# Will this change to a Trainium2 kernel pass its check?

The kernel runs 3 model parts in a row (gptneo, yuan, nllbd) on the 8 cores of one Trainium2 chip. It is written with Tile and Bass and kept as a source tree under src/, which a build step joins into one file. The check builds it, runs it in the instruction-level simulator with the race detector on, and compares the outputs with a reference. The source before the change passes.

## The change

~~~diff
--- a/src/gptneo/weights.py
+++ b/src/gptneo/weights.py
@@ -1,12 +1,15 @@
 from src.common.kinds import P
 from src.gptneo.config import KD, KU, UP_PIECE
-def load_up(env, place):
+AHEAD = 2
+def load_up(env, place, table):
     src, chunks, loads = env.ins["gptneo_w_up"].rearrange("(k p) f -> p k f", p=P), [], []
     for k in range(KD // UP_PIECE):
         tile = place(f"up{k}")
         loads.append((tile, [(tile[:], src[:, k * UP_PIECE : (k + 1) * UP_PIECE, :])]))
         chunks += [tile[:, i, :] for i in range(UP_PIECE)]
-    env.stream.together(loads)
+    env.stream.together(loads[:AHEAD])
+    table.load()
+    env.stream.together(loads[AHEAD:])
     return chunks, [tile for tile, _ in loads]
 def load_down(env, place, side):
     src = env.ins["gptneo_w_down"].rearrange("(c p) d -> p c d", p=P)
--- a/src/nllbd/prepare.py
+++ /dev/null
@@ -1,17 +0,0 @@
-from src.common.project import prepare_lift
-from src.common.kinds import P
-from src.nllbd.config import COLUMNS
-WEIGHTS = {"a": "qkv", "c": "wcq", "m": "up"}
-def weights(tiles, block):
-    tile = tiles[WEIGHTS[block]]
-    if block == "a":
-        return lambda r: tile[:, r, :, :].rearrange("p n c -> p (n c)")
-    return lambda r: tile[:, r, :]
-def run(env, place, tiles, row, block):
-    at, n = COLUMNS[block]
-    gain, bias = f"nllbd_g_{block}", f"nllbd_b_{block}"
-    mean, lift = place(f"mean_{block}"), place(f"bias_{block}")
-    banks = [env.arena.bank(f"nllbd_lift_{block}{i}", 6 + i, [P, n]) for i in range(2)]
-    prepare_lift(env, lambda r: env.vectors.col16(gain, r), lambda r: env.vectors.col16(bias, r), weights(tiles, block), row[:, at : at + n], n, mean[:], lift[:], [b[:] for b in banks])
-    return mean, lift
-
--- a/src/schedule.py
+++ b/src/schedule.py
@@ -37,7 +37,7 @@
     x = s.neo("x")
     env.stream.load(x, (x[:], env.ins["gptneo_x"][:, :]))
     s.tables = Tables(env)
-    ups, downs = neo_weights.load_up(env, s.neo), neo_weights.load_down(env, s.neo, s.tables.second.as_load())
+    ups, downs = neo_weights.load_up(env, s.neo, s.tables.first), neo_weights.load_down(env, s.neo, s.tables.second.as_load())
     env.consts, env.warm = Consts(env), Warm(env)
     pid = env.nc.gpsimd.partition_id()
     xn = neo_norm.scales(env, s.neo, x)
--- a/src/tables.py
+++ b/src/tables.py
@@ -8,5 +8,4 @@
         for block in COLUMNS:
             self.second.add(f"nllbd_g_{block}", f"nllbd_b_{block}", *(f"nllbd_{b}" for b in BIASES[block]))
         self.second.add("nllbd_b_ck", "nllbd_b_cv", "nllbd_b_o", "nllbd_b_co", "nllbd_b_down")
-        self.first.load()
 
--- a/src/yuan/config.py
+++ b/src/yuan/config.py
@@ -19,7 +19,7 @@
 POSITIONS = 16
 KEY_PIECES = HEADS * PAST // POSITIONS
 STAGES = KEY_PIECES
-PASSING, SHORT = 0, 1024
+PASSING, SHORT = 7, 1024
 RUN = 8
 SEQUENCES = 4
 BLOCKS = SEQUENCES * HEADS
~~~

## Review

The diff moves table.load() between two env.stream.together groups, deletes src/nllbd/prepare.py and sets PASSING from 0 to 7. This look asks where PASSING, SHORT, nllbd.prepare, load_up, Tables, tables.first and together( occur in src/, to find the users of each changed name.

~~~text
$ grep -rnE 'PASSING|SHORT|prepare|load_up|Tables|tables\.|together\(|STAGES' src
src/gptneo/weights.py:3:def load_up(env, place):
src/gptneo/weights.py:9:    env.stream.together(loads)
src/gptneo/weights.py:14:    env.stream.together([(tile, [(tile[:], src[:, c, :])]) for c, tile in enumerate(chunks)], side)
src/nllbd/prepare.py:1:from src.common.project import prepare_lift
src/nllbd/prepare.py:15:    prepare_lift(env, lambda r: env.vectors.col16(gain, r), lambda r: env.vectors.col16(bias, r), weights(tiles, block), row[:, at : at + n], n, mean[:], lift[:], [b[:] for b in banks])
src/schedule.py:19:from src.tables import Tables
src/schedule.py:39:    s.tables = Tables(env)
src/schedule.py:40:    ups, downs = neo_weights.load_up(env, s.neo), neo_weights.load_down(env, s.neo, s.tables.second.as_load())
src/schedule.py:44:    s.tables.first.turn(halves=False)
src/schedule.py:45:    hT = neo_norm.turn(env, s.neo, s.tables.first, xn)
src/schedule.py:47:    hidT = neo_up.run(env, s.neo, s.tables.first, hT, ups)
src/schedule.py:55:    s.tables.second.turn()
src/schedule.py:56:    s.parts = neo_hand.own_parts(env, s.neo, x, s.tables.second, pid)
src/schedule.py:58:    second = s.tables.second
src/schedule.py:109:    s.mid = center.gains(env, s.nllbd, s.tables.second, s.tiles, "a")
src/schedule.py:113:    s.bias = center.biases(env, s.nllbd, s.tables.second, s.tiles, "a")
src/schedule.py:123:    place, second, tiles = s.nllbd, s.tables.second, s.tiles
src/schedule.py:150:    place, second, tiles = s.nllbd, s.tables.second, s.tiles
src/tables.py:3:class Tables:
src/common/stream.py:9:        self.together([(tile, pieces)], run=run)
src/common/stream.py:13:    def together(self, loads, side=None, run=None):
src/common/vectors.py:21:        self.env.stream.together([self.as_load()])
src/yuan/config.py:21:STAGES = KEY_PIECES
src/yuan/config.py:22:PASSING, SHORT = 0, 1024
src/yuan/plan.py:3:from src.yuan.config import BLOCKS, E, HE, HEADS, KD, KEY_PIECES, PAST, PIECE, PIECES, POSITIONS, QKV_PIECE, OCTS, ROWS, RUN, SEQUENCES, STAGES
src/yuan/plan.py:38:    PLAN[f"stage{g}"] = ([P, POSITIONS, E], BF16, "big", (g + STAGES // 2) % STAGES * 4 * KB)
src/yuan/weights.py:2:from src.yuan.config import HEADS, KD, PAST, PASSING, PIECE, POSITIONS, QKV_PIECE, RUN, SEQUENCES, SHORT
src/yuan/weights.py:20:    return env.stream.load(tile, (tile[:], src), run=SHORT if g < PASSING else None)
~~~

PASSING and SHORT, set at src/yuan/config.py:22, are used at src/yuan/weights.py:20 alone; the word prepare occurs in src/ in src/nllbd/prepare.py alone, so nothing imports the deleted file. together( is defined at src/common/stream.py:13. This look, from that grep line, asks how load, run, side and the order of loads decide queues and semaphores.

~~~text
$ cat -n src/common/stream.py | sed -n '1,60p'
1	from src.common.order import wait_for
2	RING = 12
3	class Stream:
4	    def __init__(self, env):
5	        self.env = env
6	        self.sems = [env.tc.alloc_semaphore(f"stream{i}") for i in range(RING)]
7	        self.loads, self.gate = 0, None
8	    def load(self, tile, *pieces, run=None):
9	        self.together([(tile, pieces)], run=run)
10	        return tile
11	    def hold(self, instruction):
12	        self.gate = instruction
13	    def together(self, loads, side=None, run=None):
14	        tc, nc = self.env.tc, self.env.nc
15	        small = list(side[1]) if side else []
16	        share = -(-len(small) // len(loads))
17	        done, queue = {}, []
18	        for tile, pieces in [*loads, *([side] if side else [])]:
19	            sem = self.sems[self.loads % RING]
20	            self.loads += 1
21	            done[(sem, 16 * len(pieces))] = [tile]
22	            queue.append((sem, pieces))
23	        with tc.tile_critical(name=f"stream{self.loads}", done=done):
24	            if self.gate is not None:
25	                wait_for(tc, tc.active_crit_inst, self.gate, "the stream leaves the DMA engines to the exchange")
26	                self.gate = None
27	            for sem, pieces in queue[: len(loads)]:
28	                for out, src in pieces:
29	                    nc.sync.dma_start(out=out, in_=src, max_dma_last_dim=run).then_inc(sem, 16)
30	                for out, src in small[:share]:
31	                    nc.sync.dma_start(out=out, in_=src).then_inc(queue[-1][0], 16)
32	                small = small[share:]
~~~

src/common/stream.py:19-29 takes a semaphore per load from a ring of 12, declares 16 per piece as done, and passes run as max_dma_last_dim at line 29. This look, from src/yuan/weights.py:20 found for PASSING, asks which stage loads get run=SHORT, and with what shape.

~~~text
$ cat -n src/yuan/weights.py | sed -n '1,40p'
1	from src.common.kinds import CORES, P
2	from src.yuan.config import HEADS, KD, PAST, PASSING, PIECE, POSITIONS, QKV_PIECE, RUN, SEQUENCES, SHORT
3	def load_qkv(env, place):
4	    chunks = []
5	    for i in range(KD // QKV_PIECE):
6	        tile, pieces = place(f"qkv{i}"), []
7	        for n, name in enumerate(("yuan_w_q", "yuan_w_k", "yuan_w_v")):
8	            src = env.ins[name].rearrange("(k p) c -> p k c", p=P)
9	            pieces.append((tile[:, :, n, :], src[:, i * QKV_PIECE : (i + 1) * QKV_PIECE, :]))
10	        env.stream.load(tile, *pieces)
11	        chunks += [tile[:, j, :, :] for j in range(QKV_PIECE)]
12	    return chunks
13	def load_out(env, place, half):
14	    tile, src = place(f"wo{half}"), env.ins["yuan_w_o"].rearrange("(h p) d -> p h d", h=HEADS)
15	    return env.stream.load(tile, (tile[:], src[:, :, half * P * CORES : (half + 1) * P * CORES]))
16	def load_keys(env, place, g):
17	    h, at = divmod(g * POSITIONS, PAST)
18	    tile = place(f"stage{g}")
19	    src = env.ins["yuan_k_past"][:, h, at : at + POSITIONS, :]
20	    return env.stream.load(tile, (tile[:], src), run=SHORT if g < PASSING else None)
21	def load_values(env, place, g):
22	    tile = place(f"vals{g}")
23	    n = PIECE * SEQUENCES
24	    src = env.ins["yuan_v_past"][g * n : (g + 1) * n]
25	    src = src.rearrange("(q u) h (s j) e -> (u h s) q (j e)", u=SEQUENCES, j=RUN)
26	    return env.stream.load(tile, (tile[:].rearrange("p q j e -> p q (j e)"), src))
~~~

Lines 8-32 of src/common/stream.py show dma_start per piece on nc.sync and a wait on the gate at lines 24-26. This look, from tables.first in the diff and src/common/vectors.py:21 in the grep, asks what load does there and what tile and pieces as_load hands over.

~~~text
$ cat -n src/common/vectors.py | sed -n '1,60p'
1	from concourse import bass
2	from src.common.kinds import BF16, FP32, P
3	class Table:
4	    def __init__(self, env, name, offset, bank):
5	        self.env, self.name, self.bank = env, name, bank
6	        place = lambda what, dtype, at: env.arena.tile(f"{name}_{what}", [P, P], dtype, "vectors", offset + at)
7	        self.rows, self.cols, self.cols16 = place("rows", BF16, 0), place("cols", FP32, 256), place("cols16", BF16, 768)
8	        self.at, self.used, self.pieces = {}, 0, []
9	        env.nc.vector.memset(self.rows[:], 0.0)
10	    def add(self, *names):
11	        for name in names:
12	            source = self.env.ins[name]
13	            n, shape = source.shape[-1], source.shape
14	            flat = source[:] if len(shape) == 1 else source[0, :]
15	            rows, width = max(n // P, 1), min(n, P)
16	            self.at[name] = self.used
17	            self.pieces.append((self.rows[self.used : self.used + rows, :width], flat.rearrange("(k p) -> k p", p=width)))
18	            self.used += rows
19	        assert self.used <= P
20	    def load(self):
21	        self.env.stream.together([self.as_load()])
22	    def as_load(self):
23	        return self.rows, self.pieces
24	    def turn(self, halves=True):
25	        nc = self.env.nc
26	        turned = self.env.arena.bank(f"{self.name}_turned", self.bank, [P, P], BF16)
27	        nc.tensor.transpose(turned[:], self.rows[:], self.env.consts.eye[:])
28	        nc.vector.tensor_copy(out=self.cols[:], in_=turned[:])
29	        if halves:
30	            nc.vector.tensor_copy(out=self.cols16[:], in_=turned[:])
31	    def col(self, name, k=0, n=1):
32	        at = self.at[name] + k
33	        return self.cols[:, at : at + n]
34	    def col16(self, name, k=0, n=1):
35	        at = self.at[name] + k
36	        return self.cols16[:, at : at + n]
37	    def own_col(self, name, pid, first=0):
38	        return self.cols[:, bass.ds(pid + self.at[name] + first, 1)]
39	    def selector(self, name, k=0):
40	        at = self.at[name] + k
41	        return self.env.consts.eye[:, at : at + 1].to_broadcast([P, P])
42	    def spread(self, out, name, width=P, k=0, **flags):
43	        self.env.nc.tensor.matmul(out, lhsT=self.selector(name, k), rhs=self.rows[:, :width], start=True, stop=True, **flags)
~~~

The grep showed Tables at src/schedule.py:39, load_up and load_down at line 40, and turn at lines 44 and 55. This look, from the schedule hunk, asks what runs before and after these loads.

~~~text
$ cat -n src/schedule.py | sed -n '22,100p'
22	from src.yuan import project as yuan_project
23	from src.yuan import weights as yuan_weights
24	from src.yuan.config import KEY_PIECES, OCTS, PIECES
25	from src.yuan.plan import PLAN as YUAN
26	ALL = {ENGINE.SP, ENGINE.PE, ENGINE.Activation, ENGINE.DVE, ENGINE.Pool}
27	def run(tc, ins, outs):
28	    with tc.sbuf_pool(name="arena", bufs=1) as sbuf, tc.psum_pool(name="banks", bufs=1) as psum:
29	        env = Env(tc, ins, outs, Arena(sbuf, psum))
30	        env.stream, env.exchange = Stream(env), Exchange(env)
31	        with tc.manual_schedule(engines=ALL):
32	            s = SimpleNamespace()
33	            s.neo, s.yuan, s.nllbd = (Placer(env.arena, name, plan) for name, plan in (("neo", NEO), ("yuan", YUAN), ("nllbd", NLLBD)))
34	            for part in (gptneo, gptneo_to_yuan, yuan_scores, yuan_values, yuan_to_nllbd, self_attention, cross_attention, mlp):
35	                part(env, s)
36	def gptneo(env, s):
37	    x = s.neo("x")
38	    env.stream.load(x, (x[:], env.ins["gptneo_x"][:, :]))
39	    s.tables = Tables(env)
40	    ups, downs = neo_weights.load_up(env, s.neo), neo_weights.load_down(env, s.neo, s.tables.second.as_load())
41	    env.consts, env.warm = Consts(env), Warm(env)
42	    pid = env.nc.gpsimd.partition_id()
43	    xn = neo_norm.scales(env, s.neo, x)
44	    s.tables.first.turn(halves=False)
45	    hT = neo_norm.turn(env, s.neo, s.tables.first, xn)
46	    env.consts.later(env)
47	    hidT = neo_up.run(env, s.neo, s.tables.first, hT, ups)
48	    s.cached = keys.Keys(env, s.yuan)
49	    s.cached.load(KEY_PIECES // 2)
50	    part = neo_down.run(env, s.neo, hidT, downs)
51	    s.cached.load(2)
52	    s.qkv = yuan_weights.load_qkv(env, s.yuan)
53	    s.cached.load(KEY_PIECES // 2 - 2)
54	    s.got = neo_hand.scatter(env, s.neo, part)
55	    s.tables.second.turn()
56	    s.parts = neo_hand.own_parts(env, s.neo, x, s.tables.second, pid)
57	def gptneo_to_yuan(env, s):
58	    second = s.tables.second
59	    s.trig = rope.angles(env, s.yuan, second)
60	    s.output_bias = weights.residual_biases(env, s.nllbd, second)
61	    s.cached.turn(5)
62	    s.own, s.gath = neo_hand.settle(env, s.neo, s.got, second, s.parts)
63	    s.cached.turn(5)
64	    yuan_project.fold_gain(env, second, s.qkv, 0, 16)
65	def yuan_scores(env, s):
66	    small, gath = s.yuan("small"), s.gath
67	    s.rstd = yuan_project.scale(env, gath, small)
68	    raw_qk = yuan_project.queries_keys(env, gath, s.qkv)
69	    held = rope.tiles(s.yuan)
70	    q = rope.rotate(env, held, raw_qk, s.rstd, s.trig, 0)
71	    s.cached.begin(2)
72	    qT = rope.turn_queries(env, s.yuan, q)
73	    s.cached.keep()
74	    k = rope.rotate(env, held, raw_qk, s.rstd, s.trig, 1)
75	    raw, kept, p, s.copies = scores.banks(env), s.yuan("scores"), s.yuan("p"), s.yuan("copies")
76	    for i in range(4):
77	        scores.head(env, raw, s.cached.by_head[0], qT, 0, i * P // 4, (i + 1) * P // 4)
78	        s.cached.turn()
79	    s.wo = [yuan_weights.load_out(env, s.yuan, 0)]
80	    s.vals = [yuan_weights.load_values(env, s.yuan, g) for g in range(PIECES)]
81	    s.tiles = {}
82	    weights.load(env, s.nllbd, s.tiles, "w_a", "wo")
83	    s.wo.append(yuan_weights.load_out(env, s.yuan, 1))
84	    own_scores = soft.own_scores(env, s.yuan, q, k, small)
85	    scores.keep(env, kept, raw, 0)
86	    scores.head(env, raw, s.cached.by_head[1], qT, 1, 0, P // 4)
87	    soft.head(env, p, s.copies, scores.by_sequence(env, kept, 0), own_scores, small, 0)
88	    scores.head(env, raw, s.cached.by_head[1], qT, 1, P // 4, P)
89	    scores.keep(env, kept, raw, 1)
90	    soft.head(env, p, s.copies, scores.by_sequence(env, kept, 1), own_scores, small, 1)
91	    s.small = small
92	def yuan_values(env, s):
93	    raw_v = yuan_project.values_bank(env)
94	    yuan_project.values(env, raw_v, s.gath, s.qkv, 0, 10)
95	    spread, pz = soft.turn(env, s.copies), s.yuan("pz")
96	    yuan_project.values(env, raw_v, s.gath, s.qkv, 10, 16)
97	    v_new = yuan_project.new_values(env, s.yuan, raw_v, s.rstd)
98	    soft.spread(env, pz, spread, 0, OCTS // 4)
99	    diag = soft.diagonal(env, s.yuan, s.small)
100	    soft.spread(env, pz, spread, OCTS // 4, OCTS)
~~~

src/yuan/weights.py:20 now passes run=1024 for stages with g below 7, and by the diff first.load moves among the up loads while turn stays at src/schedule.py:44. This look, from src/common/stream.py:29, asks where the library handles max_dma_last_dim.

~~~text
$ grep -rnE max_dma_last_dim lib/concourse
(library or docs, not printed)
~~~

In the diff, load_up in src/gptneo/weights.py loops KD // UP_PIECE times and slices at AHEAD=2, and src/common/stream.py:16 divides by len(loads). This look, from those names, asks what values KD, UP_PIECE, KU, POSITIONS, E, HEADS, PAST and KB have in src/, so the group sizes and run lengths follow.

~~~text
$ grep -rnE '(^|[ ,])(KD|UP_PIECE|KU|POSITIONS|E|HEADS|PAST|P|KB)(, [A-Z_]+)* = |\.gate|stream\.hold|\"up|up\{|alloc_semaphore|stage\{' src
src/gptneo/config.py:4:KD = D // P
src/gptneo/config.py:5:KU = UNITS // P
src/gptneo/config.py:15:UP_PIECE = 2
src/gptneo/plan.py:22:    PLAN[f"up{k}"] = ([P, UP_PIECE, UNITS], BF16, "big", 32 * KB + k * UP_PIECE * UNITS * 2)
src/gptneo/up.py:10:    ring = Ring(env, "up", ("summed", "kept"), 1)
src/gptneo/weights.py:6:        tile = place(f"up{k}")
src/nllbd/config.py:3:KD = D // P
src/nllbd/config.py:4:HEADS = 16 // CORES
src/nllbd/config.py:5:E = 64
src/nllbd/config.py:10:KU = UNITS // P
src/nllbd/prepare.py:4:WEIGHTS = {"a": "qkv", "c": "wcq", "m": "up"}
src/schedule.py:129:    env.stream.hold(arrived)
src/schedule.py:154:    env.stream.hold(arrived)
src/common/section.py:4:        self.sets = [{role: env.tc.alloc_semaphore(f"{name}_{role}{i}") for role in roles} for i in range(count)]
src/common/arena.py:2:KB = 1024
src/common/stream.py:6:        self.sems = [env.tc.alloc_semaphore(f"stream{i}") for i in range(RING)]
src/common/stream.py:7:        self.loads, self.gate = 0, None
src/common/stream.py:12:        self.gate = instruction
src/common/stream.py:24:            if self.gate is not None:
src/common/stream.py:25:                wait_for(tc, tc.active_crit_inst, self.gate, "the stream leaves the DMA engines to the exchange")
src/common/stream.py:26:                self.gate = None
src/common/kinds.py:8:P = 128
src/yuan/config.py:3:KD = D // P
src/yuan/config.py:4:HEADS = 16 // CORES
src/yuan/config.py:5:E = 128
src/yuan/config.py:7:PAST = 128
src/yuan/config.py:19:POSITIONS = 16
src/yuan/plan.py:38:    PLAN[f"stage{g}"] = ([P, POSITIONS, E], BF16, "big", (g + STAGES // 2) % STAGES * 4 * KB)
src/yuan/weights.py:18:    tile = place(f"stage{g}")
~~~

The grep pointed to bass_primitives_rust.pyi:410, bass_core_rust.pyi:749 and mybir.pyi:508 and 530; stage tiles are [P, 16, 128] at src/yuan/plan.py:38 and up tiles lie in the same big region at src/gptneo/plan.py:22. This look asks what the docs say about this limit, descriptors and increments of a DMA.

~~~text
$ grep -rnE 'last_dim|MAX_DMA|descriptor.{0,60}(semaphore|increment|split|element|limit)|(semaphore|increment|16).{0,60}(DMA|dma_start)' docs
(library or docs, not printed)
~~~

The same grep named bass_core_rust.pyi:749 as the function whose limit defaults to MAX_DMA_LAST_DIM. This look asks in that file which function it is and what it returns, since src/yuan/weights.py:20 hands 1024 for a run of POSITIONS times E.

~~~text
$ cat -n lib/concourse/bass_core_rust.pyi | sed -n '725,785p'
(library or docs, not printed)
~~~

By docs/trainium-docs/engines/05-dma-engines.md lines 147-152, with then_inc(sem, 16) only the full 16 means that all data has landed, whatever k is; the stub gives just the signature of balance_dma_aps. Open hazards: an empty second group, ring reuse, consumers relying on load order. This look, from load_up, asks for D, UNITS and the readers of ups and of the first table in src/gptneo.

~~~text
$ grep -rnE '^(D|UNITS|KD|KU)[ ,]|ups|table|chunks|tiles|wait_for|tile_critical|done' src/gptneo
src/gptneo/norm.py:16:def turn(env, place, table, xn):
src/gptneo/norm.py:26:            gain, bias = table.col("gptneo_g_m", k), table.col("gptneo_b_m", k)
src/gptneo/config.py:2:D = 2048
src/gptneo/config.py:3:UNITS = 8192 // CORES
src/gptneo/config.py:4:KD = D // P
src/gptneo/config.py:5:KU = UNITS // P
src/gptneo/hand.py:8:def own_parts(env, place, x, table, pid):
src/gptneo/hand.py:12:        at = table.at["gptneo_b_down"] + h * CORES
src/gptneo/hand.py:20:def settle(env, place, got, table, parts):
src/gptneo/hand.py:29:        rows_sum(env, total[:, h, :], half, [(eye[:], xown[:, h, :]), (bias, table.rows[:])], clears=h == 0)
src/gptneo/hand.py:35:        columns_sum(env, turned[h][:], half, [(xown[:, h, :], eye[:]), (table.rows[:], bias)])
src/gptneo/up.py:6:def run(env, place, table, hT, weights):
src/gptneo/up.py:7:    nc, (chunks, tiles) = env.nc, weights
src/gptneo/up.py:15:        finished = {("summed", KU): [*hT[mine], *tiles[mine.start // UP_PIECE : mine.stop // UP_PIECE], *([] if last else banks)]}
src/gptneo/up.py:18:            finished["kept", KU] += [table.cols, *banks]
src/gptneo/up.py:23:                    one = nc.tensor.matmul(banks[c // PER_BANK][:, c % PER_BANK, :], lhsT=chunks[k][:, c * P : (c + 1) * P], rhs=hT[k][:], start=k == 0 and c % PER_BANK == 0, stop=k == KD - 1, skip_group_check=True)
src/gptneo/up.py:28:                kept = nc.scalar.activation(out=hidT[c][:], in_=banks[c // PER_BANK][:, c % PER_BANK, :], func=ACT.Gelu_apprx_tanh, bias=table.col("gptneo_b_up", c), scale=1.0)
src/gptneo/weights.py:4:    src, chunks, loads = env.ins["gptneo_w_up"].rearrange("(k p) f -> p k f", p=P), [], []
src/gptneo/weights.py:8:        chunks += [tile[:, i, :] for i in range(UP_PIECE)]
src/gptneo/weights.py:10:    return chunks, [tile for tile, _ in loads]
src/gptneo/weights.py:13:    chunks = [place(f"down{c}") for c in range(KU)]
src/gptneo/weights.py:14:    env.stream.together([(tile, [(tile[:], src[:, c, :])]) for c, tile in enumerate(chunks)], side)
src/gptneo/weights.py:15:    return chunks
~~~

src/common/stream.py:19-23 reuses a semaphore after 12 loads and hands done to tile_critical. The DMA page said two DMAs in flight on one semaphore can satisfy a count early. This look asks where the library defines done for tile_critical.

~~~text
$ grep -rnE 'done: |done=|`done`' lib/concourse
(library or docs, not printed)
~~~

src/gptneo/config.py gives KD=16, so load_up has 8 loads, split 2 and 6, neither group empty; src/gptneo/up.py:23 reads the up chunks, and up.py:28 and norm.py:26 read the first table's columns. The grep pointed to lib/concourse/tile_rust.pyi:854 for done. This look asks what that text says of reusing a semaphore.

~~~text
$ cat -n lib/concourse/tile_rust.pyi | sed -n '846,925p'
(library or docs, not printed)
~~~

The stub lines of lib/concourse/tile_rust.pyi (849-855) give the signature of tile_critical only; they did not show whether reuse of a semaphore waits. Ring reuse therefore stays open in the library. Worked on printed lines: the same seven early loads hold slots 0 to 6 before and after, merely permuted. The question now is whether the changed kernel passes.

## Verdict

1. The change issues the first table's load after two up loads, deletes src/nllbd/prepare.py, and sets run=1024 for stages 0 to 6.
2. Deleted file: the grep for prepare over src/ found the word in that file alone, so no import breaks.
3. Empty group: D=2048, P=128 and UP_PIECE=2 give 8 loads, split 2 and 6, so len(loads) at stream.py:16 is not zero.
4. Ring: x took slot 0, the table 1, ups 2 to 9. Now ups take 1 and 2, the table 3, ups 4 to 9. The 8 downs and the side keep indices 10 to 18; modulo 12 they reuse slots 0 to 6, held in both versions by x, the table and ups 0 to 4. Each load still declares its own count in done (stream.py:21). The library's wait on reuse was not seen, so this hazard is open; likely safe, since only the permutation changed.
5. Order: the rows memset (vectors.py:9) in Tables' construction precedes the load, and turn (schedule.py:44) follows it. The loaded tiles are named in done (stream.py:21), and turn, which reads rows (vectors.py:27), keeps its place behind the load.
6. Stage loads: one dma_start with one increment of 16 (stream.py:29). Stages 0 to 6 now hand over max_dma_last_dim=1024 with runs of 16 times 128 elements, and the docs make 16 the full count. The lowering itself was not seen.
7. Risk that weighs most: ring reuse. It likely comes out ordered, so the kernel passes.

Forecast: passes.

## The check

~~~text
tile_stack_gptneo_yuan_nllbd.py: 44 modules, 1325 lines
Relative error of output 0 in the simulator: 2.730e-03
Relative error of output 1 in the simulator: 4.072e-03
Relative error of output 2 in the simulator: 7.029e-03
1 passed
~~~

## What the pass rests on

The kernel passed with errors of 2.7e-03 to 7.0e-03, so the moved table load still reached turn; the output does not say why. This look, from src/gptneo/norm.py:16-26 found by the grep, asks how the columns that turn writes enter the activations, so the effect of losing the load-before-turn order can be judged.

~~~text
$ cat -n src/gptneo/norm.py | sed -n '1,40p'
1	from src.common import evac
2	from src.common.kinds import ACT, ALU, BF16, P
3	from src.common.norms import block_stats, layer_scales
4	from src.gptneo.config import EPS, KD
5	def scales(env, place, x):
6	    nc = env.nc
7	    stats, mv, rstd, shift = place("stats"), place("mv"), place("rstd"), place("shift")
8	    for i in range(4):
9	        block_stats(nc, stats[:, i, :], x[:, i * 512 : (i + 1) * 512])
10	    layer_scales(env, mv[:], rstd[:], shift[:], stats[:], EPS)
11	    xn = place("xn")
12	    for i in range(2):
13	        cut = slice(i * 1024, (i + 1) * 1024)
14	        nc.vector.tensor_scalar(out=xn[:, cut], in0=x[:, cut], scalar1=rstd[:], scalar2=shift[:], op0=ALU.mult, op1=ALU.add)
15	    return xn
16	def turn(env, place, table, xn):
17	    nc = env.nc
18	    hT = [place(f"hT{k}") for k in range(KD)]
19	    for i in range(2):
20	        turned = env.arena.bank(f"neo_turned{i}", 6 + i, [P, 8, P], BF16)
21	        for j in range(8):
22	            k = i * 8 + j
23	            nc.tensor.transpose(turned[:, j, :], xn[:, k * P : (k + 1) * P], env.consts.eye[:])
24	        for j in range(8):
25	            k = i * 8 + j
26	            gain, bias = table.col("gptneo_g_m", k), table.col("gptneo_b_m", k)
27	            evac.affine(nc, "act" if i else "dve", hT[k][:], turned[:, j, :], gain, bias)
28	    env.nc.scalar.activation(out=env.consts.spare[:], in_=env.consts.minus_half[:], func=ACT.Gelu_apprx_tanh)
29	    return hT
~~~

src/gptneo/norm.py:26-27 shows that gain and bias of every hT chunk in its loop come from the table's columns, which src/common/vectors.py:27-28 make from rows. This try issues the first table's load after turn instead of before it. Do the outputs then go wrong, or does the build or the race detector stop it?

The moved load is safe because it is still issued before turn in program order, so Tile orders the transpose of rows (src/common/vectors.py:27) after the load. The patch issues the load after turn. The transpose then reads the zeros that the memset at line 9 wrote, and Tile orders the load behind it. Nothing is unwritten or unordered, but the gain and bias columns are zero, so hT is zero and the first block adds no proper product. The kernel should finish with wrong values.

~~~diff
--- a/src/gptneo/weights.py
+++ b/src/gptneo/weights.py
@@ -8,7 +8,6 @@
         loads.append((tile, [(tile[:], src[:, k * UP_PIECE : (k + 1) * UP_PIECE, :])]))
         chunks += [tile[:, i, :] for i in range(UP_PIECE)]
     env.stream.together(loads[:AHEAD])
-    table.load()
     env.stream.together(loads[AHEAD:])
     return chunks, [tile for tile, _ in loads]
 def load_down(env, place, side):
--- a/src/schedule.py
+++ b/src/schedule.py
@@ -42,6 +42,7 @@
     pid = env.nc.gpsimd.partition_id()
     xn = neo_norm.scales(env, s.neo, x)
     s.tables.first.turn(halves=False)
+    s.tables.first.load()
     hT = neo_norm.turn(env, s.neo, s.tables.first, xn)
     env.consts.later(env)
     hidT = neo_up.run(env, s.neo, s.tables.first, hT, ups)
~~~

Likely wrong values: the build and the race detector should accept the kernel, and the comparison with the reference should fail because the first table's columns are zero when the norm and the up projection use them.

~~~text
tile_stack_gptneo_yuan_nllbd.py: 44 modules, 1325 lines
Relative error of output 0 in the simulator: 5.470e-01
Relative error of output 1 in the simulator: 5.843e-01
Relative error of output 2 in the simulator: 7.141e-01
E   AssertionError: relative error 5.469957e-01 > 2e-2 in output 0
E   assert 0.5469956685967875 < 0.02
1 failed
~~~

## Why

In the changed kernel, load_up in src/gptneo/weights.py issues the first table's load between the loads of up1 and up2, still ahead of turn at src/schedule.py:44. Turn transposes rows into cols (src/common/vectors.py:27-28), and src/gptneo/norm.py:26-27 takes gain and bias from cols for hT. With the load issued after turn, the run finished with relative errors of 5.470e-01 to 7.141e-01, which fits cols made from the zeros of the memset at src/common/vectors.py:9. That patch also moved both tables, up2 to up7 and the downs to other stream semaphores, so the order is not isolated. No run isolates semaphore reuse or run=1024 in src/yuan/weights.py. In the source before the change and these runs, the first table's load issued before turn, ahead of or amid the up loads, gave matching outputs, and issued after turn wrong values.

Read before the verdict: src/common/stream.py:1-60, src/yuan/weights.py:1-40, src/common/vectors.py:1-60, src/schedule.py:22-100, lib/concourse/bass_core_rust.pyi:725-785, lib/concourse/tile_rust.pyi:846-925.
